# Will this change to a Trainium2 kernel pass its check?

The kernel runs 3 model parts in a row (dcn, ernie, nllbd) on the 8 cores of one Trainium2 chip. It is written with Tile and Bass and kept as a source tree under src/, which a build step joins into one file. The check builds it, runs it in the instruction-level simulator with the race detector on, and compares the outputs with a reference. The source before the change passes.

## The change

~~~diff
--- a/src/plan.py
+++ b/src/plan.py
@@ -7,23 +7,23 @@
 LONG = [
     ("dcn.in", 0, 8), ("dcn.c0", 8, 13), ("dcn.d1", 12, 22), ("dcn.d2", 21, 36), ("dcn.c1", 25, 36),
     ("dcn.d3", 35, 40), ("dcn.c2", 39, 52), ("ernie.norm", 51, 63), ("nllbd.mem", 60, 66), ("ernie.qkv.a", 63, 74),
-    ("ernie.attn.a", 71, 78), ("ernie.o.a", 75, 81), ("ernie.x1.a", 78, 90), ("ernie.up.a", 87, 99),
-    ("ernie.down.a", 96, 102), ("ernie.out.a", 99, 109), ("nllbd.in", 106, 126), ("nllbd.qkv", 123, 128),
-    ("nllbd.attn", 125, 131), ("nllbd.o", 128, 142), ("nllbd.cq", 139, 148), ("nllbd.cattn", 145, 155),
-    ("nllbd.co", 152, 164), ("nllbd.up", 161, 170), ("nllbd.down", 167, 173), ("nllbd.out", 170, 197),
-    ("end", 182, 197),
+    ("ernie.attn.a", 71, 77), ("ernie.o.a", 74, 81), ("ernie.x1.a", 78, 89), ("ernie.up.a", 86, 99),
+    ("ernie.down.a", 96, 102), ("ernie.out.a", 99, 109), ("nllbd.in", 106, 126), ("nllbd.qkv", 123, 129),
+    ("nllbd.attn", 126, 132), ("nllbd.o", 129, 143), ("nllbd.cq", 140, 149), ("nllbd.cattn", 146, 156),
+    ("nllbd.co", 153, 166), ("nllbd.up", 163, 171), ("nllbd.down", 168, 174), ("nllbd.out", 171, 198),
+    ("end", 182, 198),
 ]
 NORMS = [
-    ("ernie.x1.b", 104, 136), ("ernie.x1.c", 133, 175), ("ernie.out.b", 172, 185), ("ernie.out.c", 182, 185),
-    ("end.fill", 182, 197),
+    ("ernie.x1.b", 103, 136), ("ernie.x1.c", 133, 175), ("ernie.out.b", 172, 185), ("ernie.out.c", 182, 185),
+    ("end.fill", 182, 198),
 ]
 ATTENTION = [
-    ("ernie.attn.e", 74, 87), ("ernie.attn.b", 84, 100), ("ernie.o.b", 97, 112), ("ernie.attn.c", 109, 131),
-    ("ernie.o.c", 128, 197),
+    ("ernie.attn.e", 74, 87), ("ernie.attn.b", 84, 98), ("ernie.o.b", 95, 111), ("ernie.attn.c", 108, 132),
+    ("ernie.o.c", 129, 198),
 ]
 LIGHT = [
-    ("ernie.qkv.e", 63, 77), ("ernie.qkv.b", 74, 87), ("ernie.qkv.c", 84, 112), ("nllbd.ckv", 109, 125),
-    ("ernie.up.b", 122, 159), ("ernie.down.b", 156, 175), ("ernie.up.c", 172, 181), ("ernie.down.c", 178, 197),
+    ("ernie.qkv.e", 63, 77), ("ernie.qkv.b", 74, 87), ("ernie.qkv.c", 84, 111), ("nllbd.ckv", 108, 126),
+    ("ernie.up.b", 123, 159), ("ernie.down.b", 156, 175), ("ernie.up.c", 172, 181), ("ernie.down.c", 178, 198),
 ]
 STAGES = [Stage(*s, chain) for chain, stages in enumerate((LONG, NORMS, ATTENTION, LIGHT)) for s in stages]
 FIRST, LAST = "dcn.in", "end"
~~~

## Review

The change moves stage boundaries in the four tables of src/plan.py. Which files exist in src/, so that the users of the stage tables can be found?

~~~text
$ wc -l src/*
     1 src/NAME
   206 src/build.py
    95 src/common/arena.py
    44 src/common/consts.py
    21 src/common/dims.py
    90 src/common/exchange.py
    43 src/common/kit.py
    28 src/common/mm.py
   136 src/common/model.py
    53 src/common/norms.py
    31 src/common/outputs.py
    25 src/common/pipeline.py
    24 src/common/softmax.py
    54 src/common/stream.py
    57 src/common/vectors.py
    49 src/common/weave.py
     6 src/dcn/config.py
    39 src/dcn/cross.py
    52 src/dcn/deep.py
    24 src/dcn/enter.py
    17 src/dcn/pairs.py
    65 src/dcn/plan.py
    44 src/dcn/tail.py
    62 src/ernie/attention.py
    47 src/ernie/config.py
    42 src/ernie/enter.py
    20 src/ernie/leave.py
    25 src/ernie/mlp.py
    25 src/ernie/oproj.py
    89 src/ernie/plan.py
    43 src/ernie/qkv.py
    39 src/ernie/rope.py
    31 src/ernie/shares.py
    20 src/main.py
    38 src/nllbd/attend.py
     8 src/nllbd/config.py
    10 src/nllbd/enter.py
    28 src/nllbd/leave.py
    27 src/nllbd/memory.py
    40 src/nllbd/mlp.py
    23 src/nllbd/narrow.py
    59 src/nllbd/plan.py
    32 src/nllbd/residual.py
    48 src/plan.py
   171 src/schedule.py
  2131 total
~~~

Each entry gives a name and two numbers, passed to Stage with the index of its table as the chain. How does src/common/arena.py turn start and end numbers into addresses and ordering?

~~~text
$ cat -n src/common/arena.py | sed -n '1,80p'
1	from dataclasses import dataclass
2	from src.common.dims import BANK, BANKS, P, size_of
3	ALIGN = 32
4	MARGINS = ((16.0, 20.0), (12.0, 15.0), (8.0, 15.0), (5.0, 12.0), (1.0, 10.0))
5	@dataclass(frozen=True)
6	class Stage:
7	    name: str
8	    start: float
9	    end: float
10	    chain: int = 0
11	@dataclass(frozen=True)
12	class Slot:
13	    name: str
14	    shape: tuple
15	    dtype: object
16	    born: str
17	    dies: str
18	    copies: int = 1
19	    @property
20	    def stride(self) -> int:
21	        n = size_of(self.dtype)
22	        for d in self.shape[1:]:
23	            n *= d
24	        return -(-n // ALIGN) * ALIGN
25	    @property
26	    def nbytes(self) -> int:
27	        return self.stride * self.copies
28	def place(slots: list[Slot], stages: list[Stage], margins=MARGINS[-1]) -> tuple[dict[str, int], int]:
29	    near, far = margins
30	    at = {s.name: (i, s) for i, s in enumerate(stages)}
31	    life = {}
32	    for s in slots:
33	        (a, born), (b, dies) = at[s.born], at[s.dies]
34	        assert s.name not in life and born.start <= dies.end, s.name
35	        life[s.name] = (a, born, b, dies)
36	    def before(x, y) -> bool:
37	        (_, _, end, dies), (start, born, _, _) = x, y
38	        if dies.chain == born.chain:
39	            return end < start and dies.end + near <= born.start
40	        return dies.end + far <= born.start
41	    def apart(x, y) -> bool:
42	        return before(x, y) or before(y, x)
43	    done: list[tuple[int, int, tuple]] = []
44	    offsets = {}
45	    for slot in sorted(slots, key=lambda s: (-s.nbytes, life[s.name][0], life[s.name][2])):
46	        mine = life[slot.name]
47	        busy = sorted((lo, hi) for lo, hi, other in done if not apart(mine, other))
48	        start = 0
49	        for lo, hi in busy:
50	            if start + slot.nbytes <= lo:
51	                break
52	            start = max(start, hi)
53	        offsets[slot.name] = start
54	        done.append((start, start + slot.nbytes, mine))
55	    return offsets, max(hi for _, hi, _ in done)
56	class Ring:
57	    def __init__(self, arena: "Arena", first: int, count: int, more: tuple = ()):
58	        assert first + count <= BANKS
59	        self.arena, self.banks, self.count, self.turn = arena, [*range(first, first + count), *more], count + len(more), 0
60	    def next(self, shape, dtype, name: str = "ps"):
61	        nbytes = size_of(dtype)
62	        for d in shape[1:]:
63	            nbytes *= d
64	        wide = -(-nbytes // BANK)
65	        if self.turn % self.count + wide > self.count:
66	            self.turn = 0
67	        bank = self.banks[self.turn % self.count]
68	        self.turn = (self.turn + wide) % self.count
69	        return self.arena.bank(bank, shape, dtype, name)
70	class Arena:
71	    def __init__(self, sbuf, psum, slots: list[Slot], stages: list[Stage], limit: int):
72	        self.sbuf, self.psum = sbuf, psum
73	        self.slots = {s.name: s for s in slots}
74	        for margins in MARGINS:
75	            self.offsets, self.total = place(slots, stages, margins)
76	            if self.total <= limit:
77	                break
78	        assert self.total <= limit, f"the plan takes {self.total} bytes of a partition, {limit} are there"
79	        self.tiles: dict[tuple[str, int], object] = {}
80	        self.bank_of: dict[str, int] = {}
~~~

place() packs SBUF by stage numbers, with the near margin within a chain and the far margin across chains. The tables of src/plan.py do not show where the kernel begins its work or closes its stages. In src/schedule.py, which points open and close the stages whose numbers the change moves?

~~~text
$ cat -n src/schedule.py | sed -n '81,160p'
81	def long_chain(kit):
82	    high, stage, landed = kit.ring(6, 2), kit.stage, kit.net.landed
83	    y0, y1a = kit.outputs["out0"], kit.outputs["out1.a"]
84	    kit.hooks = {
85	        "ernie.hT.all.a": [lambda: ernie_enter.gather(kit, 1)],
86	        "ernie.osum.in.a": [lambda: ernie_enter.gather(kit, 2)],
87	        "ernie.h2T.all.a": [lambda: y0.send(2)],
88	        "nllbd.in": [lambda: y0.send(2)],
89	        "nllbd.mix.own": [y1a.own],
90	        "nllbd.mix.cross": [y0.finish, y1a.finish],
91	    }
92	    yield from stage("ernie.norm", ernie_enter.run(kit, kit.ring(0, 4)))
93	    yield from rope.tables(kit, kit.ring(2, 2))
94	    yield PE, 0.2
95	    kit.vec.turn("nllbd.turned", kit.ring(7, 1))
96	    yield from stage("nllbd.mem", memory.turned(kit, kit.ring(0, 2)))
97	    yield from stage("ernie.qkv.a", qkv.run(kit, high, QUERIES["a"]))
98	    yield from stage("ernie.attn.a", attention.attend(kit, "a", (0,), high, high, high))
99	    yield from stage("ernie.o.a", oproj.run(kit, high, A))
100	    yield from stage("ernie.x1.a", oproj.norm(kit, high, A))
101	    yield PE, 0.2
102	    kit.vec.turn("nllbd.norms", high)
103	    yield from stage("ernie.up.a", mlp.up(kit, high, A))
104	    yield from stage("ernie.down.a", mlp.down(kit, high, A))
105	    y0.own()
106	    yield from stage("ernie.out.a", ernie_leave.run(kit, high, A))
107	    yield from stage("nllbd.in", nllbd_enter.send(kit))
108	    yield from nllbd_enter.begin(kit)
109	    yield from narrow.norm(kit, high, kit.sb("nllbd.in"), "a", parts=2)
110	    yield from stage("nllbd.qkv", narrow.qkv(kit, high))
111	    yield from stage("nllbd.attn", attend.own(kit, high))
112	    banks = yield from residual.begin(kit, high, "o")
113	    yield from stage("nllbd.o", residual.run(kit, banks, "o", kit.sb("nllbd.in")))
114	    yield from stage("nllbd.cq", narrow.norm(kit, high, kit.sb("nllbd.x"), "c"))
115	    yield from narrow.cross_q(kit, high)
116	    yield AFTER, "nllbd.ckv"
117	    yield from stage("nllbd.cattn", attend.cross(kit, high))
118	    banks = yield from residual.begin(kit, high, "co")
119	    yield from stage("nllbd.co", residual.run(kit, banks, "co", kit.sb("nllbd.x")))
120	    yield from stage("nllbd.up", narrow.norm(kit, high, kit.sb("nllbd.x"), "m"))
121	    yield from nllbd_mlp.up(kit, high)
122	    yield from stage("nllbd.down", nllbd_mlp.down(kit, high))
123	    ps = yield from nllbd_leave.begin(kit, high)
124	    yield from stage("nllbd.out", nllbd_leave.run(kit, ps))
125	def chains(kit) -> list[Chain]:
126	    every = (norm_chain(kit, kit.ring(5, 1)), long_chain(kit), attention_chain(kit, kit.ring(0, 3)), light_chain(kit, kit.ring(3, 2)))
127	    return [Chain(rank, groups) for rank, groups in enumerate(every)]
128	def norm_chain(kit, ring):
129	    landed = kit.net.landed
130	    def stage(name: str, groups):
131	        kit.warm_bank_taken = True
132	        yield from kit.stage(name, groups)
133	        kit.warm_bank_taken = False
134	    for c in (B, C):
135	        yield from landed(f"ernie.osum.in.{c.name}")
136	        yield from stage(f"ernie.x1.{c.name}", oproj.norm(kit, ring, c))
137	    yield from landed("ernie.part.in.b")
138	    yield from stage("ernie.out.b", ernie_leave.run(kit, ring, B))
139	    for name in ("out1.e", "out1.b"):
140	        yield POOL, 0.1
141	        kit.outputs[name].send()
142	        kit.outputs[name].own()
143	    yield from landed("ernie.part.in.c")
144	    for name in ("out1.e", "out1.b"):
145	        kit.outputs[name].finish()
146	    yield from stage("ernie.out.c", ernie_leave.run(kit, ring, C))
147	    yield POOL, 0.1
148	    kit.outputs["out1.c"].send()
149	    kit.outputs["out1.c"].own()
150	def attention_chain(kit, ring):
151	    stage = kit.stage
152	    rings = kit.ring(0, 2), kit.ring(2, 1), kit.ring(2, 1)
153	    yield AFTER, "ernie.qkv.a"
154	    yield AFTER, "ernie.qkv.e"
155	    yield from stage("ernie.attn.e", attention.attend(kit, "e", (1,), *rings))
156	    for c, blocks in ((B, (2, 3)), (C, (4, 5))):
157	        yield AFTER, f"ernie.qkv.{c.name}"
158	        yield from stage(f"ernie.attn.{c.name}", attention.attend(kit, c.name, blocks, *rings))
159	        yield from stage(f"ernie.o.{c.name}", oproj.run(kit, ring, c))
160	def light_chain(kit, ring):
~~~

The chains in src/schedule.py yield AFTER markers and engine costs to weave, whose rules were not shown. Does src/common/weave.py take any stage number into account when it picks the next group?

~~~text
$ cat -n src/common/weave.py | sed -n '1,49p'
1	from src.common.mm import DUMMY, warm
2	from src.common.model import BAR, FAST, PE, is_ap
3	AFTER = "after"
4	PATIENCE = 0.3
5	MARGIN = 0.15
6	ENOUGH, MOST = 1.06, 5.0
7	SAME = 0.12
8	def straight(groups):
9	    while True:
10	        try:
11	            next(groups)
12	        except StopIteration as end:
13	            return end.value
14	class Chain:
15	    def __init__(self, rank: int, groups):
16	        self.rank, self.groups, self.done, self.group = rank, groups, False, None
17	    def trace(self) -> None:
18	        self.group = next(self.groups, None)
19	        self.done = self.group is None
20	    def start(self, model, flags: set) -> float:
21	        engine, *rest = self.group
22	        if engine == AFTER:
23	            return 0.0 if rest[0] in flags else float("inf")
24	        return max([model.free[engine]] + [model.when_written(x) if is_ap(x) else x.when_free(model) for x in rest[1:]])
25	def weave(kit, chains: list[Chain]) -> None:
26	    model = kit.model
27	    for chain in chains:
28	        chain.trace()
29	    while any(not c.done for c in chains):
30	        waiting = [(c.start(model, kit.flags), c.rank, c) for c in chains if not c.done]
31	        start, rank, chain = min(waiting, key=lambda w: w[:2])
32	        assert start < float("inf"), [(c.rank, c.group) for c in chains]
33	        engine, *rest = chain.group
34	        if engine != AFTER:
35	            for other_start, other_rank, other in waiting:
36	                patience = min(PATIENCE, rest[0]) if other.group[0] == engine else SAME
37	                if other_rank < rank and other.group[0] != AFTER and other_start < start + patience:
38	                    start, chain = other_start, other
39	                    break
40	            model.now = start
41	            if chain.group[0] == PE:
42	                top_up(kit, start)
43	        chain.trace()
44	def top_up(kit, start: float) -> None:
45	    model = kit.model
46	    room = (start - model.free[PE] - MARGIN) / (DUMMY * FAST)
47	    missing = (ENOUGH * BAR - model.work(start)) / DUMMY
48	    if 0 < missing < MOST and room >= 1 and not kit.warm_bank_taken:
49	        warm(kit, int(min(room, missing + 1)))
~~~

weave.py picks groups by the model's times and reads no stage number, so the numbers act through place(). Among the hazards are thus bytes shared by two live tiles, and waits between chains. Which ernie slots live in the moved stages?

~~~text
$ cat -n src/ernie/plan.py | sed -n '1,80p'
1	from src.common.arena import Slot
2	from src.common.dims import BF16, CORES, D, F32, HALF, KD, P, SHARE
3	from src.common.stream import blocks
4	from src.common.vectors import Group
5	from src.ernie import rope
6	from src.ernie.config import A, BLOCKS, C, CHUNKS, HEADS, HIDDEN, MINE, PARTS, QUERIES, TOKENS
7	GROUPS = [Group("ernie.cols", {"ernie_g_a": D, "ernie_g_m": D}, "dcn.in", "dcn.c2", "ernie.x1.c")]
8	KH = HIDDEN // P
9	WIDE = SHARE * CORES
10	def query_slots(q) -> list[Slot]:
11	    at = lambda name: f"ernie.{name}.{q.name}"
12	    n = WIDE if q.keys else CORES * q.share
13	    return [
14	        Slot(at("raw"), (P, n), BF16, at("qkv"), at("qkv"), copies=3),
15	        Slot(at("rope"), (P, n), BF16, at("qkv"), at("qkv"), copies=4),
16	        *([Slot(at("vT"), (P, n), BF16, at("qkv"), at("qkv"))] if q.keys else []),
17	    ]
18	def attention_slots(name: str, keys: int) -> list[Slot]:
19	    at = lambda part: f"ernie.{part}.{name}"
20	    return [
21	        Slot(at("p"), (P, 1, keys * P), BF16, at("attn"), at("attn"), copies=3),
22	        Slot(at("pT"), (P, keys, HEADS, P), BF16, at("attn"), at("attn"), copies=2),
23	        Slot(at("sm"), (P, 3, 1), F32, at("attn"), at("attn"), copies=4),
24	    ]
25	def chunk_slots(c) -> list[Slot]:
26	    at = lambda name: f"ernie.{name}.{c.name}"
27	    first_mix = {"a": "ernie.attn.a", "b": "ernie.attn.e", "c": "ernie.attn.c"}[c.name]
28	    return [
29	        Slot(at("mix"), (P, HEADS, CORES, c.share), BF16, first_mix, at("o")),
30	        Slot(at("osum"), (P, CORES, KD, c.share), BF16, at("o"), at("x1")),
31	        Slot(at("x1T"), (P, KD, c.share), F32, at("x1"), at("out")),
32	        Slot(at("x1g"), (P, KD, c.share), F32, at("x1"), at("x1")),
33	        Slot(at("sq"), (P, KD, c.share), BF16, at("x1"), at("x1")),
34	        Slot(at("ms"), (c.share, 1), F32, at("x1"), at("x1")),
35	        Slot(at("diag"), (c.share, c.share), F32, at("x1"), at("x1")),
36	        Slot(at("h2T"), (P, KD, c.share), BF16, at("x1"), at("up")),
37	        Slot(at("th"), (P, c.tokens), F32, at("up"), at("up"), copies=2),
38	        Slot(at("act"), (P, c.tokens), F32, at("up"), at("up"), copies=2),
39	        Slot(at("hidT"), (P, KH, c.tokens), BF16, at("up"), at("down")),
40	        Slot(at("part"), (P, CORES, KD, c.share), BF16, at("down"), at("out")),
41	        Slot(at("yT"), (P, KD, c.share), BF16, at("out"), at("out")),
42	        Slot(at("y"), (c.share, D), BF16, at("out"), "end" if c is A else "end.fill"),
43	    ]
44	def landings(born: str) -> list[Slot]:
45	    out = [Slot(f"ernie.hT.all.{name}", (P, CORES, KD, SHARE), BF16, born, f"ernie.qkv.{last}") for name, last in zip("abc", "ebc")]
46	    for c in CHUNKS:
47	        at = lambda name: f"ernie.{name}.{c.name}"
48	        out += [
49	            Slot(at("osum.in"), (P, CORES, KD, c.share), BF16, born, at("x1")),
50	            Slot(at("h2T.all"), (P, CORES, KD, c.share), BF16, born, at("up")),
51	            Slot(at("part.in"), (P, CORES, KD, c.share), BF16, born, at("out")),
52	        ]
53	    return out
54	def slots() -> list[Slot]:
55	    qkv, attn = "ernie.qkv.c", "ernie.attn.c"
56	    out = [slot for q in QUERIES.values() for slot in query_slots(q)] + [slot for c in CHUNKS for slot in chunk_slots(c)]
57	    out += [slot for name, keys in (("a", 2), ("e", 2), ("b", 4), ("c", BLOCKS)) for slot in attention_slots(name, keys)]
58	    return out + [
59	        *(Slot(f"ernie.hT.{name}", (P, KD, SHARE), BF16, "ernie.norm", "ernie.attn.a") for name in "abc"[:PARTS]),
60	        Slot("ernie.wq", (P, KD, HEADS * P), BF16, "dcn.in", qkv),
61	        Slot("ernie.wk", (P, KD, P), BF16, "dcn.in", qkv),
62	        Slot("ernie.wv", (P, KD, P), BF16, "dcn.in", qkv),
63	        Slot("ernie.wo", (P, HEADS, D), BF16, "dcn.c2", f"ernie.o.{C.name}"),
64	        Slot("ernie.wg", (P, KD, HIDDEN), BF16, "ernie.norm", f"ernie.up.{C.name}"),
65	        Slot("ernie.wu", (P, KD, HIDDEN), BF16, "ernie.norm", f"ernie.up.{C.name}"),
66	        Slot("ernie.wd", (P, KH, D), BF16, "dcn.c2", f"ernie.down.{C.name}"),
67	        Slot("ernie.cs", (P, 2, BLOCKS, 64), BF16, "dcn.in", "ernie.norm"),
68	        Slot("ernie.cs2", (P, 2, BLOCKS, 64, 2), BF16, "dcn.c2", "ernie.norm"),
69	        Slot("ernie.cosT", (P, TOKENS), BF16, "ernie.norm", qkv),
70	        Slot("ernie.sinT", (P, TOKENS), BF16, "ernie.norm", qkv),
71	        Slot("ernie.y0T", (P, KD, MINE), BF16, "ernie.norm", f"ernie.x1.{C.name}"),
72	        Slot("ernie.y0g", (P, KD, MINE), F32, "ernie.norm", "ernie.norm"),
73	        Slot("ernie.junk", (P, HALF), BF16, "dcn.c2", "dcn.c2", copies=2),
74	        Slot("ernie.ss", (P, 2), F32, "dcn.c2", "ernie.norm"),
75	        Slot("ernie.diag", (P, MINE), F32, "ernie.norm", "ernie.norm"),
76	        Slot("ernie.qT", (P, HEADS, TOKENS), BF16, "ernie.qkv.a", attn),
77	        Slot("ernie.kT", (P, TOKENS), BF16, "ernie.qkv.a", attn),
78	        Slot("ernie.v", (P, BLOCKS, P), BF16, "ernie.qkv.a", attn),
79	    ]
80	def loads():
~~~

What order does light_chain give ckv against ernie.attn.b?

~~~text
$ cat -n src/schedule.py | sed -n '160,171p'
160	def light_chain(kit, ring):
161	    stage, landed = kit.stage, kit.net.landed
162	    yield AFTER, "nllbd.mem"
163	    yield from stage("ernie.qkv.e", qkv.run(kit, ring, QUERIES["e"]))
164	    for name in "bc":
165	        yield from landed(f"ernie.hT.all.{name}")
166	        yield from stage(f"ernie.qkv.{name}", qkv.run(kit, ring, QUERIES[name]))
167	    yield from stage("nllbd.ckv", memory.products(kit, ring))
168	    for c in (B, C):
169	        yield from landed(f"ernie.h2T.all.{c.name}")
170	        yield from stage(f"ernie.up.{c.name}", mlp.up(kit, ring, c))
171	        yield from stage(f"ernie.down.{c.name}", mlp.down(kit, ring, c))
~~~

light_chain runs ckv after qkv.c without waiting for ernie.attn.b. The hooks of src/schedule.py put gather(kit, 2) on ernie.osum.in.a, while hT.c is declared dead at ernie.attn.a; the code of gather was not shown. Which tile does gather in src/ernie/enter.py send, and is hT.c read after attn.a?

~~~text
$ cat -n src/ernie/enter.py | sed -n '1,42p'
1	from src.common.dims import ALU, BF16, D, HALF, KD, P, SHARE
2	from src.common.mm import busy
3	from src.common.model import DVE, PE, POOL, SCALAR, Emptied
4	from src.common.norms import root, spread
5	from src.ernie.config import EPS, MINE, PARTS
6	FIRST, REST = slice(0, SHARE), slice(SHARE, MINE)
7	def run(kit, ring):
8	    nc, y, yT, ss, gained = kit.nc, kit.sb("dcn.y"), kit.sb("ernie.y0T"), kit.sb("ernie.ss"), kit.sb("ernie.y0g")
9	    def gain(cols: slice) -> None:
10	        over = kit.vec.cols("ernie_g_a", KD, cols.stop - cols.start)
11	        nc.vector.tensor_tensor(out=gained[:, :, cols], in0=yT[:, :, cols], in1=over, op=ALU.mult)
12	    for half in range(2):
13	        ps = ring.next((P, 4, MINE), BF16)
14	        yield PE, busy(4, P), Emptied(ps), y[:, half * HALF : (half + 1) * HALF]
15	        for i in range(4):
16	            k = half * 4 + i
17	            nc.tensor.transpose(out=ps[:, i, :], in_=y[:, k * P : (k + 1) * P], identity=kit.sb("perm")[:])
18	        yield (DVE if half else SCALAR), 0.35, ps[:]
19	        copy = nc.vector.tensor_copy if half else nc.scalar.copy
20	        copy(out=yT[:, half * 4 : half * 4 + 4, :], in_=ps[:])
21	    yield DVE, 0.2, ss[:]
22	    nc.vector.tensor_tensor(out=ss[:, 0:1], in0=ss[:, 0:1], in1=ss[:, 1:2], op=ALU.add)
23	    nc.vector.tensor_scalar(out=ss[:, 0:1], in0=ss[:, 0:1], scalar1=1.0 / D, scalar2=EPS, op0=ALU.mult, op1=ALU.add)
24	    yield POOL, 0.6, ss[:]
25	    root(kit, ss[:, 0:1], P)
26	    yield DVE, 0.4, yT[:]
27	    gain(FIRST)
28	    rstd = yield from spread(kit, ring, ss[:, 0:1], kit.sb("ernie.diag")[:], kit.sb("perm32")[:])
29	    for part in range(PARTS):
30	        if part == 1:
31	            yield DVE, 0.8, yT[:]
32	            gain(REST)
33	        yield DVE, 0.4, rstd[:]
34	        cols = slice(part * SHARE, (part + 1) * SHARE)
35	        over = rstd[:, cols].unsqueeze(1).broadcast_to([P, KD, SHARE])
36	        nc.vector.tensor_tensor(out=kit.sb(f"ernie.hT.{'abc'[part]}")[:], in0=gained[:, :, cols], in1=over, op=ALU.mult)
37	        if part == 0:
38	            yield POOL, 0.1, kit.sb("ernie.hT.a")[:]
39	            gather(kit, 0)
40	def gather(kit, part: int) -> None:
41	    name = "abc"[part]
42	    kit.net.gather(f"ernie.hT.all.{name}", kit.sb(f"ernie.hT.{name}")[:], "R p k t -> S p R k t")
~~~

How a hook is fired is not settled by src/schedule.py. In src/common/exchange.py, when do the hooks run?

~~~text
$ cat -n src/common/exchange.py | sed -n '1,80p'
1	from contextlib import contextmanager
2	from concourse import mybir
3	from concourse.libnrt import get_dma_mask_from_physical
4	from concourse.replica_groups import PhysicalAddress, logical_to_physical_core_id
5	from src.common.dims import CORES, GROUPS
6	from src.common.model import POOL
7	from src.common.weave import AFTER
8	ARM = mybir.EngineType.Pool
9	FIXED, RATE = 5.0, 0.11e6
10	ALL_ENGINES = 16
11	def address(arm, rank: int):
12	    logical = arm.logical - arm.logical % CORES + rank
13	    return PhysicalAddress.from_phys(logical_to_physical_core_id(logical, arm.node_id_4), node_id=arm.node_id_4)
14	def target(arm, rank: int) -> dict:
15	    pa = address(arm, rank)
16	    return {"pid": pa.pnc, "routing_id": pa.rid, "dma_engine_mask": get_dma_mask_from_physical(arm.pa.phys, pa.phys)}
17	def incoming(arm, rank: int) -> int:
18	    return get_dma_mask_from_physical(address(arm, rank).phys, arm.pa.phys).bit_count()
19	class Exchange:
20	    def __init__(self, kit, cc, landings: dict):
21	        self.kit, self.cc, self.landings = kit, cc, landings
22	        self.sem = dict(zip(landings, cc.sems, strict=True))
23	        self.rings_free = 0.0
24	        self.last = None
25	    def _touch(self, name: str) -> None:
26	        some = self.landings[name]
27	        while len(some.shape) > 2:
28	            some = some[:, 0]
29	        readers, self.kit.model.readers = self.kit.model.readers, {}
30	        self.kit.nc.gpsimd.tensor_copy(out=self.kit.sb("fence")[:1, :1], in_=some[:1, :1])
31	        self.kit.model.readers = readers
32	    def _read(self, name: str, inst) -> None:
33	        kit = self.kit
34	        self.last = None if self.last == name else self.last
35	        kit.event(name, inst)
36	        if name in kit.hooks:
37	            fence = kit.nc.gpsimd.memset(kit.sb("fence")[:], 0.0)
38	            sync = mybir.DependencyInfo(mybir.DependencyClass.Sync, mybir.DependencyReason.DATA)
39	            kit.tc.add_manual_dep(fence.ins, inst.ins.name, sync, reason="sends behind a landed exchange")
40	            for send in kit.hooks[name]:
41	                send()
42	    def _broadcast(self, name: str, src, **form) -> None:
43	        if name not in self.kit.exchanges and self.last:
44	            self._touch(self.last)
45	            self.last = None
46	        model, out, sem = self.kit.model, self.landings[name], self.sem[name]
47	        inc = self.cc.remote_dma_broadcast_einops(out, src, remote_sem=sem, **form)
48	        self.cc.wait_inc(sem, inc, acquire=[out])
49	        start = max(model.free[POOL], model.when_written(src))
50	        model.free[POOL] = start + 0.05
51	        nbytes = out.nbytes() / RATE
52	        if name in self.kit.exchanges:
53	            arrival = start + self.kit.exchanges[name] + 0.5 * max(0.0, self.rings_free - start)
54	        else:
55	            arrival = max(start, self.rings_free) + nbytes + FIXED
56	        self.rings_free = max(start, self.rings_free) + nbytes
57	        model.arrives(out, arrival)
58	        self.kit.flags.add(f"{name}.sent")
59	        if name in self.kit.exchanges:
60	            model.readers[out.tensor.name] = lambda inst: self._read(name, inst)
61	            self.last = name
62	    def gather(self, name: str, src, pattern: str, sizes=None) -> None:
63	        self._broadcast(name, src, repeat=pattern, sizes=sizes)
64	    def scatter(self, name: str, src, pattern: str, sizes=None) -> None:
65	        self._broadcast(name, src, rearrange=pattern, sizes=sizes)
66	    def landed(self, name: str):
67	        if f"{name}.sent" not in self.kit.flags:
68	            yield AFTER, f"{name}.sent"
69	    def swap_pairs(self, name: str, pieces: list) -> None:
70	        out, sem = self.landings[name], self.sem[name]
71	        for arm in self.kit.tc.SwitchCoreId([ARM]):
72	            for piece, src in pieces:
73	                self.cc.remote_dma(piece(out), src, remote_sem=sem, **target(arm, arm.logical % CORES ^ 1))
74	        self.cc.wait_inc(sem, ALL_ENGINES * len(pieces), acquire=[out])
75	    def to_first(self, name: str, piece, src) -> None:
76	        sem = self.sem[name]
77	        for arm in self.kit.tc.SwitchCoreId([ARM]):
78	            rank = arm.logical % CORES
79	            if rank:
80	                self.cc.remote_dma(piece(rank), src, remote_sem=sem, **target(arm, 0))
~~~

gather(2) sends hT.c when ernie.osum.in.a is first read. The stages o.a and x1.a run oproj.run and oproj.norm, whose bodies were not shown. Which tiles born at x1.a are written first there?

~~~text
$ cat -n src/ernie/oproj.py | sed -n '1,25p'
1	from src.common.dims import ALU, F32, KD, P
2	from src.common.model import DVE, POOL
3	from src.common.norms import end_mean_square, mean_square, spread
4	from src.ernie import shares
5	from src.ernie.config import EPS, HEADS
6	def run(kit, ring, c):
7	    wo, mix = kit.sb("ernie.wo"), kit.sb(f"ernie.mix.{c.name}")
8	    terms = [(lambda n, h=h: wo[:, h, n * P : (n + 1) * P], mix[:, h, :, :]) for h in range(HEADS)]
9	    yield from shares.scatter(kit, ring, c, "osum", terms)
10	def norm(kit, ring, c):
11	    at = lambda name: kit.sb(f"ernie.{name}.{c.name}")
12	    nc, x1T, h2T, gained = kit.nc, at("x1T"), at("h2T"), at("x1g")
13	    ps = yield from shares.total(kit, ring, c, "osum")
14	    yield DVE, 0.4, ps[:]
15	    nc.vector.tensor_tensor(out=x1T[:], in0=ps[:], in1=kit.sb("ernie.y0T")[:, :, c.mine], op=ALU.add)
16	    ps = ring.next((c.share, 1), F32)
17	    yield from mean_square(kit, ps, x1T[:], at("sq")[:])
18	    yield from end_mean_square(kit, at("ms")[:], ps[:], EPS)
19	    yield DVE, 0.4, x1T[:]
20	    nc.vector.tensor_tensor(out=gained[:], in0=x1T[:], in1=kit.vec.cols("ernie_g_m", KD, c.share), op=ALU.mult)
21	    rstd = yield from spread(kit, ring, at("ms")[:], at("diag")[:], kit.sb("ident32")[: c.share, : c.share])
22	    yield DVE, 0.4, rstd[:]
23	    nc.vector.tensor_tensor(out=h2T[:], in0=gained[:], in1=rstd[:].unsqueeze(1).broadcast_to([P, KD, c.share]), op=ALU.mult)
24	    yield POOL, 0.1, h2T[:]
25	    kit.net.gather(f"ernie.h2T.all.{c.name}", h2T[:], "R p k t -> S p R k t")
~~~

oproj.norm takes its sums from shares.total, whose body was not shown. Which instruction in src/ernie/shares.py reads ernie.osum.in.a first, and does it come after the sb calls for x1T, x1g and h2T?

~~~text
$ cat -n src/ernie/shares.py | sed -n '1,31p'
1	from src.common.dims import CORES, F32, HALF, KD, P
2	from src.common.mm import accumulate, busy, in_units
3	from src.common.model import DVE, PE, POOL, SCALAR, Emptied
4	def scatter(kit, ring, c, name: str, terms):
5	    nc, out = kit.nc, kit.sb(f"ernie.{name}.{c.name}")
6	    per_bank = HALF // c.tokens
7	    step = min(2, per_bank)
8	    def empty(ps, n0: int):
9	        for n in range(n0, n0 + per_bank, step):
10	            on_dve = n // step % 2
11	            yield (DVE if on_dve else SCALAR), 0.15 + step * c.tokens / 1100, ps[:]
12	            copy = nc.vector.tensor_copy if on_dve else nc.scalar.copy
13	            part = ps[:, n - n0 : n - n0 + step, :].rearrange("p n (s c) -> p n s c", s=CORES)
14	            copy(out=out[:, :, n : n + step, :].rearrange("p s n c -> p n s c"), in_=part)
15	    full = None
16	    for n0 in range(0, KD, per_bank):
17	        ps = ring.next((P, per_bank, c.tokens), F32)
18	        for n in range(n0, n0 + per_bank):
19	            yield PE, busy(len(terms), c.tokens), *([Emptied(ps)] if n == n0 else []), *(rhs for _, rhs in terms)
20	            accumulate(nc, ps[:, n - n0, :], [(weight(n), rhs) for weight, rhs in terms])
21	            if n == n0 and full:
22	                yield from empty(*full)
23	        full = ps, n0
24	    yield from empty(*full)
25	    yield POOL, 0.1, out[:]
26	    kit.net.scatter(f"ernie.{name}.in.{c.name}", out[:], "R p S n t -> S p R n t")
27	def total(kit, ring, c, name: str):
28	    landed = kit.sb(f"ernie.{name}.in.{c.name}")
29	    ps = ring.next((P, KD, c.share), F32)
30	    yield from in_units(kit.nc, ps, ps[:], [(kit.sb("ident")[:], landed[:, r, :, :]) for r in range(CORES)], KD * c.share)
31	    return ps
~~~

Those lines settle the order: total() reads osum.in.a inside norm(), after its sb calls for x1T, h2T and x1g. What do the pages in docs/ say of a tile whose offset covers that of an older tile?

~~~text
$ grep -rnE 'offset=|explicit offset|same (bytes|memory|addresses)|overlapp' docs
(library or docs, not printed)
~~~

The docs search pointed to 02-tile.md lines 48 to 62: what do they say of waits and late reads?

~~~text
$ cat -n docs/trainium-docs/programming-models/02-tile.md | sed -n '46,66p'
(library or docs, not printed)
~~~

For tiles placed with offset=, the page says that Tile holds back the first write of a tile until the last use of each tile that was written before it on the same bytes. Does the plan fit its limit, and does each new sharing keep that order?

## Verdict

1. The change edits stage numbers in src/plan.py; place() in src/common/arena.py turns them into SBUF offsets. weave.py picks groups by the model's times and reads no stage number, so the traced order likely stays.
2. Memory: Arena (lines 74 to 78) takes the first margin pair that fits the limit; with (5,12) and (1,10) as the last pairs, a fit is likely, not proved.
3. ernie.hT.c is declared dead at attn.a (77), yet gather(2) reads it when osum.in.a is first read. 77+1<=78 lets x1.a tiles share its bytes under near 1 only. In oproj.norm total() comes before the write of x1T, so gather(2) precedes it: closed.
4. Cross-chain pairs: attn.b to ckv (98+10=108), o.b to up.b and qkv.c to nllbd.qkv (111+12=123), qkv.c to nllbd.attn (111+15=126). The .sent flags put o.b before up.b, by way of ernie.x1.b; the flags read give no order for the other three pairs, whose program order rests on modelled times with these margins. Open, weighed as small.
5. By the page, Tile makes the first write of a tile placed with offset= wait for the last use of the tiles that were written before it on the same bytes; the change leaves that as it was.
6. The weightiest risk is step 4; it likely does not fire.

Forecast: passes.

## The check

~~~text
tile_stack_dcn_ernie_nllbd.py: 43 modules, 1969 lines
Relative error of output 0 in the simulator: 3.301e-03
Relative error of output 1 in the simulator: 4.540e-03
Relative error of output 2 in the simulator: 5.548e-03
1 passed
~~~

## What the pass rests on

The check passed. The safety rests on place() keeping slots of different chains apart by stage numbers. ernie.wg and ernie.wu have one size and one life; in src/ernie/mlp.py, does the same stage read both in turn, so that shared bytes would block?

~~~text
$ cat -n src/ernie/mlp.py | sed -n '1,25p'
1	from src.common.dims import ACT, ALU, F32, KD, P
2	from src.common.mm import in_units
3	from src.common.model import DVE, SCALAR
4	from src.ernie import shares
5	from src.ernie.config import HIDDEN
6	KH = HIDDEN // P
7	def up(kit, ring, c):
8	    nc, hid, every, n = kit.nc, kit.sb(f"ernie.hidT.{c.name}"), kit.sb(f"ernie.h2T.all.{c.name}"), c.tokens
9	    def project(name: str, m: int):
10	        w, ps = kit.sb(name), ring.next((P, n), F32)
11	        yield from in_units(nc, ps, ps[:], [(w[:, k, m * P : (m + 1) * P], every[:, :, k, :]) for k in range(KD)], n)
12	        return ps
13	    for m in range(KH):
14	        th, act = kit.sb(f"ernie.th.{c.name}", m), kit.sb(f"ernie.act.{c.name}", m)
15	        gate = yield from project("ernie.wg", m)
16	        yield SCALAR, 0.17 + n / 1200, gate[:]
17	        nc.scalar.activation(out=th[:], in_=gate[:], func=ACT.Tanh, scale=0.5)
18	        value = yield from project("ernie.wu", m)
19	        yield DVE, 0.15 + n / 960, th[:]
20	        nc.vector.scalar_tensor_tensor(out=act[:], in0=th[:], scalar=1.0, in1=gate[:], op0=ALU.add, op1=ALU.mult)
21	        yield DVE, 0.15 + n / 960, value[:]
22	        nc.vector.scalar_tensor_tensor(out=hid[:, m, :], in0=act[:], scalar=0.5, in1=value[:], op0=ALU.mult, op1=ALU.mult)
23	def down(kit, ring, c):
24	    wd, hid = kit.sb("ernie.wd"), kit.sb(f"ernie.hidT.{c.name}")
25	    yield from shares.scatter(kit, ring, c, "part", [(lambda n, m=m: wd[:, m, n * P : (n + 1) * P], hid[:, m, :]) for m in range(KH)])
~~~

The loads of ernie were not shown beyond line 80 of src/ernie/plan.py. Are wg and wu loaded once each, one right after the other?

~~~text
$ cat -n src/ernie/plan.py | sed -n '80,89p'
80	def loads():
81	    heads = [blocks("ernie.wk", "ernie_w_k", KD, 0, P), blocks("ernie.wq", "ernie_w_q", KD, 0, HEADS * P), blocks("ernie.wv", "ernie_w_v", KD, 0, P)]
82	    return {
83	        "cols": [g.load() for g in GROUPS],
84	        "rope": [rope.load()],
85	        "heads": heads,
86	        "out": [blocks("ernie.wo", "ernie_w_o", HEADS, 0, D)],
87	        "up": [blocks("ernie.wg", "ernie_w_gate", KD, 0, HIDDEN), blocks("ernie.wu", "ernie_w_up", KD, 0, HIDDEN)],
88	        "down": [blocks("ernie.wd", "ernie_w_down", KH, 0, D)],
89	    }
~~~

Those lines show that mlp.up reads ernie.wg and then ernie.wu for each m, and that both are loaded once, in that order. What does the check say when place() no longer compares the stage numbers of different chains?

Line 40 of src/common/arena.py lets a slot reuse bytes across chains only when the declared end plus the far margin is not above the later start; the moved stage numbers act through it. Without it ernie.wg and ernie.wu, both born in the long chain and dying in the light chain, can share bytes. The load of wu then waits for the last use of wg, but mlp.up reads wu between reads of wg, on one engine in traced order. The build should report a deadlock.

~~~diff
--- a/src/common/arena.py
+++ b/src/common/arena.py
@@ -37,7 +37,7 @@
         (_, _, end, dies), (start, born, _, _) = x, y
         if dies.chain == born.chain:
             return end < start and dies.end + near <= born.start
-        return dies.end + far <= born.start
+        return True
     def apart(x, y) -> bool:
         return before(x, y) or before(y, x)
     done: list[tuple[int, int, tuple]] = []
~~~

Deadlock at the build: Tile's scheduler should report a tile slot or release that is never freed, with instructions waiting on each other, likely at a slot that crosses chains, before the 8 cores run.

~~~text
tile_stack_dcn_ernie_nllbd.py: 43 modules, 1969 lines
E   concourse.bass_interp.DeadlockException: Deadlock detected!
E   Tile ernie_hT_all_b_0_111 (needed by I-128, InstRemoteDMABroadcastHostgenTriggerAnt from src/common/exchange.py:89) is waiting for a slot of tag 'offset=0 bytes=4096 bufs=1 align_bytes=32' of pool 'sbuf' (bufs=1); all of that tag's slots are held by ernie_hT_all_a_0_110.
E   Tile ernie_hT_all_c_0_112 (needed by I-128, InstRemoteDMABroadcastHostgenTriggerAnt from src/common/exchange.py:89) is waiting for a slot of tag 'offset=0 bytes=4096 bufs=1 align_bytes=32' of pool 'sbuf' (bufs=1); all of that tag's slots are held by ernie_hT_all_a_0_110.
E   Tile ernie_osum_in_b_0_116 (needed by I-128, InstRemoteDMABroadcastHostgenTriggerAnt from src/common/exchange.py:89) is waiting for a slot of tag 'offset=0 bytes=6144 bufs=1 align_bytes=32' of pool 'sbuf' (bufs=1); live tiles on the bytes of that tag's free slots: ernie_hT_all_a_0_110.
E   Tile ernie_h2T_all_b_0_117 (needed by I-128, InstRemoteDMABroadcastHostgenTriggerAnt from src/common/exchange.py:89) is waiting for a slot of tag 'offset=0 bytes=6144 bufs=1 align_bytes=32' of pool 'sbuf' (bufs=1); live tiles on the bytes of that tag's free slots: ernie_hT_all_a_0_110.
E   Tile ernie_part_in_b_0_118 (needed by I-128, InstRemoteDMABroadcastHostgenTriggerAnt from src/common/exchange.py:89) is waiting for a slot of tag 'offset=0 bytes=6144 bufs=1 align_bytes=32' of pool 'sbuf' (bufs=1); live tiles on the bytes of that tag's free slots: ernie_hT_all_a_0_110.
E   Tile ernie_osum_in_c_0_119 (needed by I-128, InstRemoteDMABroadcastHostgenTriggerAnt from src/common/exchange.py:89) is waiting for a slot of tag 'offset=0 bytes=4096 bufs=1 align_bytes=32' of pool 'sbuf' (bufs=1); all of that tag's slots are held by ernie_hT_all_a_0_110.
E   Tile ernie_h2T_all_c_0_120 (needed by I-128, InstRemoteDMABroadcastHostgenTriggerAnt from src/common/exchange.py:89) is waiting for a slot of tag 'offset=0 bytes=4096 bufs=1 align_bytes=32' of pool 'sbuf' (bufs=1); all of that tag's slots are held by ernie_hT_all_a_0_110.
E   Tile ernie_part_in_c_0_121 (needed by I-128, InstRemoteDMABroadcastHostgenTriggerAnt from src/common/exchange.py:89) is waiting for a slot of tag 'offset=0 bytes=4096 bufs=1 align_bytes=32' of pool 'sbuf' (bufs=1); all of that tag's slots are held by ernie_hT_all_a_0_110.
E   If the tiles on a line above must be live at the same time, raise bufs= for their tag or give some of them another tag.
E   If tiles on the same bytes must be live at the same time, give one of them other bytes, for example with offset= or a larger ring window.
Core 0 deadlocked waiting for tile slot ernie_hT_all_b_0_111 (space=SB, bytes=524288, tag=Some("offset=0 bytes=4096 bufs=1 align_bytes=32_sbuf_95")) in I-128
Core 0 deadlocked waiting for tile slot ernie_hT_all_c_0_112 (space=SB, bytes=524288, tag=Some("offset=0 bytes=4096 bufs=1 align_bytes=32_sbuf_95")) in I-128
Core 0 deadlocked waiting for tile slot ernie_osum_in_b_0_116 (space=SB, bytes=786432, tag=Some("offset=0 bytes=6144 bufs=1 align_bytes=32_sbuf_95")) in I-128
Core 0 deadlocked waiting for tile slot ernie_h2T_all_b_0_117 (space=SB, bytes=786432, tag=Some("offset=0 bytes=6144 bufs=1 align_bytes=32_sbuf_95")) in I-128
Core 0 deadlocked waiting for tile slot ernie_part_in_b_0_118 (space=SB, bytes=786432, tag=Some("offset=0 bytes=6144 bufs=1 align_bytes=32_sbuf_95")) in I-128
Core 0 deadlocked waiting for tile slot ernie_osum_in_c_0_119 (space=SB, bytes=524288, tag=Some("offset=0 bytes=4096 bufs=1 align_bytes=32_sbuf_95")) in I-128
Core 0 deadlocked waiting for tile slot ernie_h2T_all_c_0_120 (space=SB, bytes=524288, tag=Some("offset=0 bytes=4096 bufs=1 align_bytes=32_sbuf_95")) in I-128
Core 0 deadlocked waiting for tile slot ernie_part_in_c_0_121 (space=SB, bytes=524288, tag=Some("offset=0 bytes=4096 bufs=1 align_bytes=32_sbuf_95")) in I-128
(cores stuck: [0]; every core's waits and its program are in check.log)
1 failed
~~~

## Why

place() in src/common/arena.py turns the stage numbers of src/plan.py into SBUF offsets. Where one slot dies in another chain than the next is born in, line 40 counts the first as over once its declared end plus the far margin is not above the other's start. The changed kernel passed. With line 40 returning True, the build ended in a deadlock: ernie_hT_all_b and seven other landing tiles, all needed by I-128 (src/common/exchange.py:89), waited for bytes held by ernie_hT_all_a. That bears out the comparison across chains as a whole; the runs isolate neither the moved numbers nor the pairs of step 4. The deadlock was forecast, but for ernie.wg and ernie.wu, which the messages do not name.

Here placement with the comparison across chains passed, and placement without it deadlocked at the build on landing tiles given overlapping bytes.

Read before the verdict: src/common/arena.py:1-80, src/schedule.py:81-160, src/common/weave.py:1-49, src/ernie/plan.py:1-80, src/schedule.py:160-171, src/ernie/enter.py:1-42, src/common/exchange.py:1-80, src/ernie/oproj.py:1-25, src/ernie/shares.py:1-31, docs/trainium-docs/programming-models/02-tile.md:46-66.
